# Will this change to a Trainium2 kernel pass its check?

The kernel runs 3 model parts in a row (gpt2xl, stablelm, starcoder3) on the 8 cores of one Trainium2 chip. It is written with Tile and Bass and kept as a source tree under src/, which a build step joins into one file. The check builds it, runs it in the instruction-level simulator with the race detector on, and compares the outputs with a reference. The source before the change passes.

## The change

~~~diff
--- a/src/gpt2xl/head24.py
+++ b/src/gpt2xl/head24.py
@@ -39,9 +39,10 @@
     p = cx.arena.tile("p24", [96, 768], BF16)
     sums, low = (cx.arena.tile("small", [96, 1], F32, i) for i in (7, 8))
     softmax.exponentials(cx, p, sums, s, 1.0, low)
+    yield from pause(2)
     nc.vector.reciprocal(sums, sums)
     nc.vector.tensor_scalar_mul(p, p, sums)
-    yield from pause(3)
+    yield
     pt = cx.arena.tile("pt24", [96, 8, 96], BF16)
     turned = cx.arena.bank("tr", [96, 8, 96], BF16)
     for r in range(8):
--- a/src/schedule.py
+++ b/src/schedule.py
@@ -57,10 +57,10 @@
         st.y0 = {j: cx.ex.boxes[f"y0_{j}"] if j < 2 else gathered[j - 2] for j in range(6)}
         st.y0T = cx.arena.tile("y0T", [128, 13, 96], BF16)
         weave(mlp_up.chunk(cx, st, "A"), (ln2.chunk(cx, st, "B"), 2))
-        plan2.down_loads(cx, st2)
         run_stages(mlp_down.tile(cx, st, "A", 0), mlp_down.tile(cx, st, "A", 1), mlp_up.local(cx, st, "B"))
         weave(mlp_up.chunk(cx, st, "B"), mlp_down.finish(cx, st, "A", (0, 1)))
-        plan3.query_loads(cx, st3, after=st.y0[1])
+        plan2.down_loads(cx, st2, after=st.y0[1])
+        plan3.query_loads(cx, st3)
         plan3.value_loads(cx, st3)
         cx.ex.open(tiles(cx, BOXES2), plan2.PUSHES + plan3.EARLY_PUSHES)
         run_stages(norm2.run(cx, st2, st.y0), gate_up.run(cx, st2))
@@ -68,6 +68,7 @@
         qkv3.rotation(cx, st3)
         cache.start(cx, st3)
         run_stages(down2.run(cx, st2, ("spec16", "spec8")), cache.run(cx, st3))
+        down2.scatter(cx, st2)
         plan3.o_loads(cx, st3, after=cx.ex.boxes["spec8"])
         cx.ex.open(tiles(cx, BOXES3) | {"y0_rest": gathered[:], "y1_gathered": gathered1[:]}, plan.LATE_PUSHES + plan2.LATE_PUSHES + plan3.PUSHES)
         third_layer(cx, st, st2, st3)
@@ -90,17 +91,17 @@
     ln2.start(cx, st)
     mlp_up.start(cx, st)
     weave(attention.tiles(cx, st, c), chain(head24.attend(cx, st), oproj.chunk(cx, st, "A")))
-    norm = ln2.chunk(cx, st, "A")
+    norm, project = ln2.chunk(cx, st, "A"), oproj.chunk(cx, st, "B")
     steps(norm, 3)
-    weave(norm, oproj.chunk(cx, st, "B"))
-    run_stages(mlp_up.local(cx, st, "A"))
+    steps(project, 1)
+    run_stages(norm, project, mlp_up.local(cx, st, "A"))
 def third_layer(cx, st, st2, st3):
     weave(norm3.run(cx, st3, st.y0[0]), mlp_down.tile(cx, st, "B", 2))
-    run_stages(qkv3.run(cx, st3))
-    run_stages(norm3.residual(cx, st3), output2.run(cx, st2, st.rows["A"]), mlp_down.tile(cx, st, "B", 3))
-    weave(chain(scores.queries(cx, st3), scores.new_keys(cx, st3), scores.run(cx, st3)), chain(mlp_down.tile(cx, st, "B", 4), mlp_down.tile(cx, st, "B", 5)))
-    weave(mix.run(cx, st3), mlp_down.finish(cx, st, "B", (2, 3)))
-    run_stages(mlp_down.finish(cx, st, "B", (4, 5)))
+    run_stages(norm3.residual(cx, st3), qkv3.run(cx, st3))
+    run_stages(output2.run(cx, st2, st.rows["A"]), mlp_down.tile(cx, st, "B", 3))
+    attend = chain(scores.queries(cx, st3), scores.new_keys(cx, st3), scores.run(cx, st3), mix.run(cx, st3))
+    weave(attend, chain(mlp_down.tile(cx, st, "B", 4), mlp_down.tile(cx, st, "B", 5)))
+    run_stages(mlp_down.finish(cx, st, "B", (2, 3)), mlp_down.finish(cx, st, "B", (4, 5)))
     run_stages(mix.columns(cx, st3), oproj3.run(cx, st3))
 def tiles(cx, boxes):
     return {n: cx.arena.tile("box_" + n, s, *(t or [BF16])) for n, (s, _, _, *t) in boxes.items()}
--- a/src/stablelm/down.py
+++ b/src/stablelm/down.py
@@ -2,11 +2,13 @@
 from src.common.context import BF16
 from src.stablelm.config import D, DOWN_CUT, KT_HID
 def run(cx, st, boxes):
-    for j in (0, 1):
-        part = down.new_part(cx, D)
+    st.part = [down.new_part(cx, D), down.new_part(cx, D)]
+    for j, part in enumerate(st.part):
         yield from down.partial_rows(cx, part, lambda k, r: st.hid[:r, k, 128 * j : 128 * j + 128], KT_HID, st.wdn, D, DOWN_CUT)
         if j == 0:
             for name, rows in zip(boxes, (slice(1, 33, 2), slice(33, 49, 2))):
                 cx.ex.gather_rows(cx.ex.boxes[name], part[rows, :])
+def scatter(cx, st):
+    for j, part in enumerate(st.part):
         cx.ex.scatter_rows(cx.ex.boxes[f"d2_{j}"], part)
 
--- a/src/stablelm/plan.py
+++ b/src/stablelm/plan.py
@@ -27,6 +27,6 @@
         cx.stream.load(t, pieces, after=after, short=True)
         st.parts.append(t)
         st.wgu += [t[:, k] for k in range(hi - lo)]
-def down_loads(cx, st):
-    st.wdn = Weights(cx, "wdn2", [D], [((), cx.ins["stablelm_w_down"][:, :])], FF_OWN, (3,), pad=False)
+def down_loads(cx, st, after):
+    st.wdn = Weights(cx, "wdn2", [D], [((), cx.ins["stablelm_w_down"][:, :])], FF_OWN, (3,), pad=False, after=after)
 
--- a/src/starcoder3/plan.py
+++ b/src/starcoder3/plan.py
@@ -10,12 +10,12 @@
     Region("wq3", 24 * OWN_COLS * 2, "mlpB", "l3a"), Region("wkv3", 24 * 64 * 2, "attn", "l3a"), Region("wo3", 24 * OWN_COLS * 2, "l3a", "l3c"),
     Region("kn", BLOCKS * 128 * 2, "l2b", "l3a", 6), Region("kT3", PAIRS * KEYS * 2, "l2b", "l3b"), Region("v3", BLOCKS * 128 * 2, "mlpB", "l3c", PAIRS),
     Region("rot", 256, "l2b", "l3b"), Region("sgn", 4, "l2b", "l3a"), Region("bo3", OWN_COLS * 2, "mlpB", "l3b"),
-    Region("x3T", 768, "l3a", "l3b"), Region("h3T", 1152, "l3a", "l3a"), Region("x3r", D * 2, "l3b", "l3b"), Region("x3o", OWN_COLS * 4, "l3b", "l3c"),
+    Region("x3T", 768, "l3a", "l3b"), Region("h3T", 1152, "l3a", "l3a"), Region("x3r", D * 2, "l3a", "l3b"), Region("x3o", OWN_COLS * 4, "l3a", "l3c"),
     *(Region("ln3" + n, size, "l3a", "l3a") for n, size in (("_c", 1536), ("_sq", 768), ("_t", 1536), ("_mean", 96), ("_rstd", 96), ("_bits", 96))),
     Region("q3T", 3 * TOKENS * 2, "l3a", "l3a"), Region("kv3T", TOKENS * 2, "l3a", "l3a"), Region("q3r", 448 * 2, "l3a", "l3b"),
     Region("qp", PAIRS * 32 * 2, "l3b", "l3b"), Region("kn3", PAIRS * 2, "l3b", "l3b"),
-    Region("p3", KEYS * 2, "l3b", "l3c", 2), Region("pt3", BLOCKS * 128 * 2, "l3c", "l3c", 2), Region("ptl", 256, "l3c", "l3c", 2),
-    Region("mix3", 144, "l3c", "l3c"), Region("mix3r", OWN_COLS * 2, "l3c", "l3c"), Region("m3T", 24 * TOKENS * 2, "l3c", "l3c"), Region("y2o", OWN_COLS * 2, "l3c", "l3c"), Region("y2c", 144, "l3c", "l3c", 2),
+    Region("p3", KEYS * 2, "l3b", "l3c", 2), Region("pt3", BLOCKS * 128 * 2, "l3b", "l3c", 2), Region("ptl", 256, "l3b", "l3c", 2),
+    Region("mix3", 144, "l3b", "l3c"), Region("mix3r", OWN_COLS * 2, "l3b", "l3c"), Region("m3T", 24 * TOKENS * 2, "l3c", "l3c"), Region("y2o", OWN_COLS * 2, "l3c", "l3c"), Region("y2c", 144, "l3c", "l3c", 2),
 ]
 EARLY_BOXES = {"spec16": ([128, Y1], "l2n", "l3a"), "spec8": ([64, Y1], "l2n", "l3a")}
 BOXES = {"q3": ([24, OWN_COLS], "l3a", "l3b"), "kv3": ([1, 3, 2, 8, 32], "l3a", "l3c"), "m3": ([24, 8, OWN_COLS], "l3a", "l3c"),
@@ -25,8 +25,8 @@
     v = {k[11:]: a for k, a in cx.ins.items() if k.startswith("starcoder3_")}
     return [("g3", [(0, 0, v["g_a"])]), ("b3", [(0, 0, v["b_a"])]), ("bq3", [(0, 0, v["b_q"])]), ("bkv3", [(0, 0, v["b_k"]), (0, 32, v["b_v"])]),
             *((n, [(0, 0, v[n][0]), (1, 0, v[n][0])]) for n in ("cos", "sin"))]
-def query_loads(cx, st, after):
-    st.wq = Weights(cx, "wq3", [OWN_COLS], [((), cx.ins["starcoder3_w_q"][:, :])], D, (12,), after=after)
+def query_loads(cx, st):
+    st.wq = Weights(cx, "wq3", [OWN_COLS], [((), cx.ins["starcoder3_w_q"][:, :])], D, (12,))
 def key_value_loads(cx, st, after):
     ins = cx.ins
     st.wkv = Weights(cx, "wkv3", [2, 32], [((i,), ins["starcoder3_" + n][:, :]) for i, n in enumerate(("w_k", "w_v"))], D, after=after)
~~~

## Review

In what order are loads, pushes, phases and stages issued in src/schedule.py?

~~~text
$ cat -n src/schedule.py | sed -n '1,80p'
1	from contextlib import ExitStack
2	from types import SimpleNamespace
3	from src.common.arena import Arena, Region, dtype_bytes
4	from src.common.consts import Consts, Vectors
5	from src.common.context import BF16, Context
6	from src.common.exchange import Exchange
7	from src.common.stream import Stream
8	from src.common.weave import by_hand, chain, run as run_stages, steps, weave
9	from src.gpt2xl import attention, head24, ln1, ln2, mlp_down, mlp_up, oproj, plan, qkv
10	from src.gpt2xl.config import D, STEPS
11	from src.stablelm import down as down2, gate_up, norm as norm2, output as output2, plan as plan2
12	from src.stablelm.config import D as D2
13	from src.starcoder3 import cache, mix, norm as norm3, oproj as oproj3, plan as plan3, qkv as qkv3, scores
14	PHASES = ["ln1", "qkv", "attn", "ob", "dn", "mlpB", "l2n", "l2a", "l2b", "l3a", "l3b", "l3c"]
15	RINGS = {"acc": [(0, 1), (1, 1)], "tr": [(2, 1)], "mix": [(3, 1)], "wide": [(4, 2), (6, 2)], "half": [(4, 1), (6, 1)],
16	         "quad": [(4, 1), (5, 1), (6, 1), (7, 1)], "odd": [(5, 1), (7, 1)], "triple": [(4, 3)], "pair": [(0, 2)]}
17	BOXES2 = plan2.BOXES | plan3.EARLY_BOXES
18	BOXES3 = plan.LATE_BOXES | plan3.BOXES
19	ALL_BOXES = plan.BOXES | plan.MIDDLE_BOXES | BOXES2 | BOXES3
20	COMMON = [
21	    Region("ones", 256, "ln1", "l3c"), Region("ident", 256, "ln1", "l3c"), Region("causal", 256, "ln1", "attn"),
22	    Region("stack16", 32, "ln1", "l3c"), Region("stack8", 32, "ln1", "l3c"), *(Region(f"vec{i}", 256, "ln1", "l3c") for i in range(4)), *(Region(f"vec{i}_rows", 128, "ln1", "qkv") for i in range(4)),
23	    *(Region("ln_" + n, b, "ln1", "mlpB", 4) for n, b in (("stats", 128), ("mv", 8), ("bits", 4), ("var", 4), ("low", 4))),
24	]
25	def run(tc, ins, outs):
26	    cx = Context(tc, ins, outs)
27	    cx.core, cx.parts, cx.lows = tc.nc.partition_id(), 0, 0
28	    with ExitStack() as stack:
29	        boxes = [Region("box_" + n, shape_bytes(s, *t), a, b) for n, (s, a, b, *t) in ALL_BOXES.items()]
30	        cx.arena = Arena(tc, stack, COMMON + plan.REGIONS + plan2.REGIONS + plan3.REGIONS + boxes, PHASES, RINGS)
31	        cx.stream = Stream(cx)
32	        layers(cx)
33	def layers(cx):
34	    nc = cx.nc
35	    st, st2, st3 = SimpleNamespace(x={}, x2={}, hid={}, sums={}, mix={}, rows={}), SimpleNamespace(wgu=[], parts=[]), SimpleNamespace()
36	    ln1.load(cx, st, ("own",), ("sync", "scalar"))
37	    ln1.load(cx, st, (0, 1))
38	    cx.consts, cx.vec = Consts(cx), Vectors()
39	    vectors = [cx.vec.load(cx, "vec0", plan.early_vectors(cx), "scalar")]
40	    plan.small_loads(cx, st)
41	    plan.qkv_loads(cx, st)
42	    ln1.load(cx, st, (2, 3, 4, 5))
43	    plan.last_head_loads(cx, st)
44	    plan.o_loads(cx, st)
45	    plan.up_loads(cx, st)
46	    ln1.start(cx, st)
47	    cx.ex = Exchange(cx)
48	    cx.ex.open(tiles(cx, plan.BOXES), plan.PUSHES)
49	    qkv.start(cx, st)
50	    oproj.start(cx, st)
51	    head24.start(cx, st)
52	    with by_hand(cx):
53	        first_half(cx, st, st2, st3, vectors)
54	        gathered = nc.dram_tensor("y0_gathered", [4, 128, D], BF16)
55	        gathered1 = nc.dram_tensor("y1_gathered", [2, 128, D2], BF16)
56	        cx.ex.open(tiles(cx, plan.MIDDLE_BOXES), plan.MIDDLE_PUSHES)
57	        st.y0 = {j: cx.ex.boxes[f"y0_{j}"] if j < 2 else gathered[j - 2] for j in range(6)}
58	        st.y0T = cx.arena.tile("y0T", [128, 13, 96], BF16)
59	        weave(mlp_up.chunk(cx, st, "A"), (ln2.chunk(cx, st, "B"), 2))
60	        plan2.down_loads(cx, st2)
61	        run_stages(mlp_down.tile(cx, st, "A", 0), mlp_down.tile(cx, st, "A", 1), mlp_up.local(cx, st, "B"))
62	        weave(mlp_up.chunk(cx, st, "B"), mlp_down.finish(cx, st, "A", (0, 1)))
63	        plan3.query_loads(cx, st3, after=st.y0[1])
64	        plan3.value_loads(cx, st3)
65	        cx.ex.open(tiles(cx, BOXES2), plan2.PUSHES + plan3.EARLY_PUSHES)
66	        run_stages(norm2.run(cx, st2, st.y0), gate_up.run(cx, st2))
67	        plan3.key_loads(cx, st3)
68	        qkv3.rotation(cx, st3)
69	        cache.start(cx, st3)
70	        run_stages(down2.run(cx, st2, ("spec16", "spec8")), cache.run(cx, st3))
71	        plan3.o_loads(cx, st3, after=cx.ex.boxes["spec8"])
72	        cx.ex.open(tiles(cx, BOXES3) | {"y0_rest": gathered[:], "y1_gathered": gathered1[:]}, plan.LATE_PUSHES + plan2.LATE_PUSHES + plan3.PUSHES)
73	        third_layer(cx, st, st2, st3)
74	    cx.ex.close()
75	def first_half(cx, st, st2, st3, vectors):
76	    a, b, c = STEPS
77	    ln1.statistics(cx, st)
78	    vectors += [cx.vec.load(cx, f"vec{i + 1}", v(cx)) for i, v in enumerate((plan.late_vectors, plan2.vectors, plan3.vectors))]
79	    cx.vec.turn(cx, vectors[0])
80	    run_stages(ln1.normalize(cx, st, a), ln1.columns(cx, st, a, "quad"), qkv.third_head(cx, st))
~~~

The schedule builds one Arena over PHASES and the Regions. How does the arena place regions and the slots of one region?

~~~text
$ cat -n src/common/arena.py | sed -n '1,80p'
1	import random
2	from dataclasses import dataclass
3	PARTITION_BYTES = 212_480
4	BANK_BYTES = 2048
5	@dataclass(frozen=True)
6	class Region:
7	    name: str
8	    bytes: int
9	    first: str
10	    last: str
11	    slots: int = 1
12	    @property
13	    def span(self):
14	        return -(-self.bytes // 32) * 32 * self.slots
15	def place(regions, live, rank):
16	    placed, offsets, top = [], {}, 0
17	    for r in sorted(regions, key=rank):
18	        a, b = live[r.name]
19	        at = 0
20	        for lo, hi, first, last in placed:
21	            if first <= b and a <= last and lo < at + r.span:
22	                at = max(at, hi)
23	        offsets[r.name] = at
24	        top = max(top, at + r.span)
25	        placed.append((at, at + r.span, a, b))
26	        placed.sort()
27	    return offsets, top
28	def fit(regions, phases, tries=400):
29	    live = {r.name: (phases.index(r.first), phases.index(r.last)) for r in regions}
30	    best = None
31	    for seed in range(tries):
32	        shake = random.Random(seed)
33	        weight = {r.name: r.span * (1 + (seed > 0) * shake.uniform(-0.6, 0.6)) for r in regions}
34	        offsets, top = place(regions, live, lambda r: (-weight[r.name], r.name))
35	        if best is None or top < best[1]:
36	            best = offsets, top
37	        if top <= PARTITION_BYTES:
38	            return best
39	    raise AssertionError(f"SBUF plan needs {best[1]} bytes per partition")
40	class Arena:
41	    def __init__(self, tc, stack, regions, phases, rings):
42	        self.regions = {r.name: r for r in regions}
43	        self.offsets, self.top = fit(regions, phases)
44	        self.sbuf = stack.enter_context(tc.sbuf_pool(name="arena", bufs=1))
45	        self.psum = stack.enter_context(tc.psum_pool(name="banks", bufs=1))
46	        self.rings, self.turn, self.made = rings, dict.fromkeys(rings, 0), 0
47	    def tile(self, name, shape, dtype, slot=0, at=0):
48	        r = self.regions[name]
49	        size = dtype_bytes(dtype)
50	        for n in shape[1:]:
51	            size *= n
52	        assert at + size <= r.bytes and slot < r.slots, (name, shape, at + size, r.bytes)
53	        self.made += 1
54	        where = self.offsets[name] + slot * (r.span // r.slots) + at
55	        return self.sbuf.tile(list(shape), dtype, offset=where, name=f"{name}_{self.made}", tag=f"{name}_{self.made}")
56	    def bank(self, ring, shape, dtype):
57	        runs = self.rings[ring]
58	        first, count = runs[self.turn[ring] % len(runs)]
59	        self.turn[ring] += 1
60	        size = dtype_bytes(dtype)
61	        for n in shape[1:]:
62	            size *= n
63	        assert size <= count * BANK_BYTES, (ring, shape)
64	        self.made += 1
65	        return self.psum.tile(list(shape), dtype, offset=first * BANK_BYTES, name=f"{ring}_{self.made}", tag=f"{ring}_{self.made}")
66	def dtype_bytes(dtype):
67	    return 4 if "32" in str(dtype) else 2
~~~

The change moves scatter_rows behind a later stage and the wdn2 loads behind the stages that stood between them and the wq3 loads. How does Exchange count pushes, gathers and scatters, and what waits on them?

~~~text
$ cat -n src/common/exchange.py | sed -n '1,80p'
1	from src.common.context import CORES
2	class Exchange:
3	    def __init__(self, cx):
4	        self.cx, self.boxes, self.opened, self.used = cx, {}, None, 0
5	    def open(self, boxes, pushes):
6	        self.close()
7	        self.boxes.update(boxes)
8	        self.opened = self.cx.tc.collective(replica_groups=[list(range(CORES))], shared_outs=list(boxes.values()), sems=pushes)
9	        self.cc, self.used = self.opened.__enter__(), 0
10	    def close(self):
11	        if self.opened:
12	            self.opened.__exit__(None, None, None)
13	    def push(self, dst, src, pattern, mode, **sizes):
14	        sem = self.cc.sems[self.used]
15	        self.used += 1
16	        inc = self.cc.remote_dma_broadcast_einops(dst, src, remote_sem=sem, sizes=sizes or None, **{mode: pattern})
17	        self.cc.wait_inc(sem, inc, acquire=[dst])
18	    def scatter_rows(self, dst, src):
19	        self.push(dst, src, "R (S a) c -> S (R a) c", "rearrange", S=CORES, a=src.shape[0] // CORES)
20	    def scatter_side(self, dst, src):
21	        self.push(dst, src, "R (S a) c -> S a R c", "rearrange", S=CORES, a=src.shape[0] // CORES)
22	    def gather_rows(self, dst, src):
23	        self.push(dst, src, "R a c -> S (R a) c", "repeat")
24	    def gather_side(self, dst, src):
25	        self.push(dst, src, "R a c -> S a R c", "repeat")
~~~

Two results: arena.bank hands out rings by turn, Exchange assigns semaphores by push order. Hazards named: SBUF sharing from widened Regions; PSUM banks shared among newly interleaved stages; push order against PUSHES once the d2 scatter moves; life of the part tiles. Which PUSHES, regions and boxes does src/stablelm/plan.py define?

~~~text
$ cat -n src/stablelm/plan.py | sed -n '1,40p'
1	from src.common.arena import Region
2	from src.common.context import BF16
3	from src.common.stream import Weights, tiled
4	from src.stablelm.config import D, FF_OWN, GATE, UP, WIDTH, Y0
5	EIGHT = ("core_a", "core_b", "hbm")
6	SHARDS = {"stablelm_w_gate": (None, EIGHT), "stablelm_w_up": (None, EIGHT), "stablelm_w_down": (EIGHT, None)}
7	REGIONS = [
8	    Region("wgu", 16 * WIDTH * 2, "attn", "l2a"), Region("wdn2", 6 * D * 2, "mlpB", "l2b"),
9	    Region("n2", 3200, "l2n", "l2n", 2), Region("h2T", 16 * 192 * 2, "l2n", "l2a"),
10	    Region("silu", 768, "l2a", "l2a", 2), Region("hid2", 6 * 256 * 2, "l2a", "l2b"),
11	    Region("y1T", 1024, "l3b", "l3c"), Region("y1r", 4096, "l3b", "l3c"),
12	]
13	BOXES = {"d2_0": ([128, D], "l2n", "l3c"), "d2_1": ([128, D], "l2n", "l3c")}
14	PUSHES, LATE_PUSHES = 2, 2
15	def vectors(cx):
16	    return [(n + "2", [(0, 0, v[:Y0]), (25, 0, v[Y0 + 384 :]), (26, 0, v[Y0 : Y0 + 384])]) for n in "gb" for v in [cx.ins[f"stablelm_{n}_m"]]]
17	def gate_up_loads(cx, st, parts, after=None):
18	    for lo, hi in ((4 * p, 4 * p + 4) for p in parts):
19	        t = cx.arena.tile("wgu", [128, hi - lo, WIDTH], BF16, at=lo * WIDTH * 2)
20	        pieces = []
21	        for name, at in (("w_gate", GATE), ("w_up", UP)):
22	            w, out = cx.ins["stablelm_" + name], slice(at, at + FF_OWN)
23	            if lo < 12:
24	                pieces += tiled(t[:, :, out], w[128 * lo : 128 * hi], 128 * (hi - lo))
25	            else:
26	                pieces += [(t[0:64, 0, out], w[1536:Y0]), (t[64:128, 0, out], w[Y0 + 384 :])] + tiled(t[:, 1:4, out], w[Y0 : Y0 + 384], 384)
27	        cx.stream.load(t, pieces, after=after, short=True)
28	        st.parts.append(t)
29	        st.wgu += [t[:, k] for k in range(hi - lo)]
30	def down_loads(cx, st):
31	    st.wdn = Weights(cx, "wdn2", [D], [((), cx.ins["stablelm_w_down"][:, :])], FF_OWN, (3,), pad=False)
~~~

The exchange lines showed semaphores taken by push order. Which boxes, pushes and loads does src/starcoder3/plan.py define?

~~~text
$ cat -n src/starcoder3/plan.py | sed -n '1,60p'
1	from src.common.arena import Region
2	from src.common.context import BF16
3	from src.common.stream import Weights
4	from src.starcoder3.config import BLOCKS, D, HEAD, KEYS, OWN_COLS, PAIRS, TOKENS, Y1
5	EIGHT = ("core_a", "core_b", "hbm")
6	SHARDS = {"starcoder3_" + n: s for n, s in {
7	    "w_q": (None, EIGHT), "b_q": (EIGHT,), "w_k": (None, EIGHT), "b_k": (EIGHT,), "w_v": (None, EIGHT), "b_v": (EIGHT,),
8	    "k_past": (EIGHT, None, None, None), "v_past": (EIGHT, None, None, None), "w_o": (None, EIGHT), "b_o": (EIGHT,)}.items()}
9	REGIONS = [
10	    Region("wq3", 24 * OWN_COLS * 2, "mlpB", "l3a"), Region("wkv3", 24 * 64 * 2, "attn", "l3a"), Region("wo3", 24 * OWN_COLS * 2, "l3a", "l3c"),
11	    Region("kn", BLOCKS * 128 * 2, "l2b", "l3a", 6), Region("kT3", PAIRS * KEYS * 2, "l2b", "l3b"), Region("v3", BLOCKS * 128 * 2, "mlpB", "l3c", PAIRS),
12	    Region("rot", 256, "l2b", "l3b"), Region("sgn", 4, "l2b", "l3a"), Region("bo3", OWN_COLS * 2, "mlpB", "l3b"),
13	    Region("x3T", 768, "l3a", "l3b"), Region("h3T", 1152, "l3a", "l3a"), Region("x3r", D * 2, "l3b", "l3b"), Region("x3o", OWN_COLS * 4, "l3b", "l3c"),
14	    *(Region("ln3" + n, size, "l3a", "l3a") for n, size in (("_c", 1536), ("_sq", 768), ("_t", 1536), ("_mean", 96), ("_rstd", 96), ("_bits", 96))),
15	    Region("q3T", 3 * TOKENS * 2, "l3a", "l3a"), Region("kv3T", TOKENS * 2, "l3a", "l3a"), Region("q3r", 448 * 2, "l3a", "l3b"),
16	    Region("qp", PAIRS * 32 * 2, "l3b", "l3b"), Region("kn3", PAIRS * 2, "l3b", "l3b"),
17	    Region("p3", KEYS * 2, "l3b", "l3c", 2), Region("pt3", BLOCKS * 128 * 2, "l3c", "l3c", 2), Region("ptl", 256, "l3c", "l3c", 2),
18	    Region("mix3", 144, "l3c", "l3c"), Region("mix3r", OWN_COLS * 2, "l3c", "l3c"), Region("m3T", 24 * TOKENS * 2, "l3c", "l3c"), Region("y2o", OWN_COLS * 2, "l3c", "l3c"), Region("y2c", 144, "l3c", "l3c", 2),
19	]
20	EARLY_BOXES = {"spec16": ([128, Y1], "l2n", "l3a"), "spec8": ([64, Y1], "l2n", "l3a")}
21	BOXES = {"q3": ([24, OWN_COLS], "l3a", "l3b"), "kv3": ([1, 3, 2, 8, 32], "l3a", "l3c"), "m3": ([24, 8, OWN_COLS], "l3a", "l3c"),
22	         "y2": ([24, 8, OWN_COLS], "l3a", "l3c")}
23	EARLY_PUSHES, PUSHES = 2, 2 + 1 + 1
24	def vectors(cx):
25	    v = {k[11:]: a for k, a in cx.ins.items() if k.startswith("starcoder3_")}
26	    return [("g3", [(0, 0, v["g_a"])]), ("b3", [(0, 0, v["b_a"])]), ("bq3", [(0, 0, v["b_q"])]), ("bkv3", [(0, 0, v["b_k"]), (0, 32, v["b_v"])]),
27	            *((n, [(0, 0, v[n][0]), (1, 0, v[n][0])]) for n in ("cos", "sin"))]
28	def query_loads(cx, st, after):
29	    st.wq = Weights(cx, "wq3", [OWN_COLS], [((), cx.ins["starcoder3_w_q"][:, :])], D, (12,), after=after)
30	def key_value_loads(cx, st, after):
31	    ins = cx.ins
32	    st.wkv = Weights(cx, "wkv3", [2, 32], [((i,), ins["starcoder3_" + n][:, :]) for i, n in enumerate(("w_k", "w_v"))], D, after=after)
33	def cache_pieces(dst, cache, i):
34	    src = cache[i // 2, i % 2].rearrange("(p b) e -> p b e", b=BLOCKS)
35	    return [(dst[:, a:b], src[:, a:b]) for a, b in ((0, 4), (4, 8), (8, 11))]
36	def key_loads(cx, st):
37	    st.kn = [cx.arena.tile("kn", [128, BLOCKS, HEAD], BF16, i) for i in range(PAIRS)]
38	    for i, k in enumerate(st.kn):
39	        cx.stream.load(k, cache_pieces(k, cx.ins["starcoder3_k_past"], i))
40	def value_loads(cx, st):
41	    st.v = [cx.arena.tile("v3", [128, BLOCKS, HEAD], BF16, i) for i in range(PAIRS)]
42	    for i in range(PAIRS):
43	        cx.stream.load(st.v[i], cache_pieces(st.v[i], cx.ins["starcoder3_v_past"], i))
44	    st.bo = cx.arena.tile("bo3", [TOKENS, OWN_COLS], BF16)
45	    cx.stream.load(st.bo, [(st.bo, cx.ins["starcoder3_b_o"][:].partition_broadcast(TOKENS))])
46	def o_loads(cx, st, after):
47	    st.wo = Weights(cx, "wo3", [OWN_COLS], [((), cx.ins["starcoder3_w_o"][:, :])], D, (12,), after=after)
~~~

The schedule joins plan.REGIONS and the PUSHES of src/gpt2xl/plan.py. What are they, and what is the life of the regions and boxes of src/gpt2xl/plan.py?

~~~text
$ cat -n src/gpt2xl/plan.py | sed -n '1,80p'
1	import numpy as np
2	from src.common.arena import Region
3	from src.common.context import BF16, F32
4	from src.common.stream import Weights
5	from src.gpt2xl.config import CHUNKS, D, FF_LOCAL, FF_OWN, LAST_HEAD, QKV, own_span, span
6	LN2_PHASES = {"A": ("attn", "attn"), "B": ("ob", "ob")}
7	REGIONS = [
8	    Region("x", 3200, "ln1", "qkv", 5), Region("n", 3200, "ln1", "qkv", 3), Region("xo", 3200, "ln1", "qkv"), Region("no", 3200, "ln1", "qkv"),
9	    Region("hT", 19968, "ln1", "qkv"), Region("hTo", 2496, "ln1", "qkv"), Region("xbT", 4992, "ln1", "attn"),
10	    Region("w3", 14976, "ln1", "qkv"), Region("w2", 3328, "ln1", "qkv"), Region("w24", 4992, "ln1", "qkv"), Region("wo", 41600, "ln1", "attn"),
11	    Region("wup", 19968, "ln1", "mlpB"), Region("wupL", 6656, "ln1", "dn"),
12	    Region("wdn", 19200, "attn", "l3c"), Region("wdnL", 6400, "attn", "l3c"),
13	    Region("qk", 1536, "ln1", "attn", 5), Region("v", 2304, "ln1", "attn"),
14	    Region("p", 1536, "qkv", "attn", 3), Region("pt", 1536, "qkv", "attn", 2), Region("mixr", 384, "qkv", "attn", 2),
15	    Region("small", 32, "ln1", "l3c", 9),
16	    Region("p24", 1536, "attn", "attn"), Region("pt24", 1536, "attn", "attn"),
17	    Region("kvr", 256, "qkv", "attn"), Region("q24", 192, "ln1", "attn"), Region("k24", 1536, "ln1", "attn"),
18	    Region("mask24", 1536, "ln1", "attn"), Region("keys24", 3072, "ln1", "ln1"), Region("tok24", 4, "ln1", "ln1"),
19	    Region("mixT", 2496, "ln1", "attn"), Region("h2o", 2496, "attn", "dn"),
20	    Region("hidA", 3072, "ob", "dn"), Region("hidB", 6144, "mlpB", "l3c"), Region("hidL", 384, "attn", "l3c"),
21	    Region("part", 4096, "dn", "l3c", 2), Region("xd", 4992, "attn", "l3c"),
22	    Region("y0T", 2496, "dn", "l3c"), Region("y0r", 3200, "dn", "l3c"), Region("y0rB", 3200, "l3b", "l3c", 2),
23	    Region("bv", 384, "ln1", "qkv"), Region("bkv", 256, "ln1", "qkv"),
24	    Region("ln2A_x", 4 * 13 * 32, "attn", "attn"), Region("ln2B_x", 4 * 13 * 64, "attn", "ob"),
25	    *(Region("ln2" + c + s, n * own_span(c)[1] * 13, *LN2_PHASES[c]) for c in CHUNKS for s, n in (("_t", 4), ("_sq", 2))),
26	    *(Region("ln2" + c + s, 4 * own_span(c)[1], *LN2_PHASES[c]) for c in CHUNKS for s in ("_mean", "_rstd", "_bits")),
27	]
28	BOXES = {"stats1": ([128, 6, 2], "ln1", "qkv", F32), "kv24": ([96, 8, 128], "ln1", "attn"), "mix": ([128, 8, QKV], "ln1", "attn"), "h2A": ([128, 8, 13, 32], "ln1", "ob")}
29	MIDDLE_BOXES = {"stats2": ([128, 2, 2], "ob", "l2n", F32), "h2B": ([128, 8, 13, 64], "ob", "mlpB"), **{f"part{j}": ([128, D], "ob", "dn") for j in (0, 1)},
30	                "y0_0": ([128, D], "ob", "l3a"), "y0_1": ([128, D], "ob", "l2n")}
31	LATE_BOXES = {f"part{j}": ([128, D], "l3a", "l3c") for j in range(2, 6)}
32	PUSHES, MIDDLE_PUSHES, LATE_PUSHES = 1 + 1 + 6 + 1, 1 + 2 + 2 + 1, 8
33	def early_vectors(cx):
34	    v = {k[7:]: a for k, a in cx.ins.items() if k.startswith("gpt2xl_")}
35	    q, k = v["b_q"], v["b_k"]
36	    return [("g_a", [(0, 0, v["g_a"])]), ("b_a", [(0, 0, v["b_a"])]), ("q01", [(0, 0, q[cx.own(0, QKV, 128)])]), ("k01", [(0, 0, k[cx.own(0, QKV, 128)])]),
37	            ("q2", [(0, 0, q[cx.own(128, QKV, 64)]), (1, 0, k[cx.own(128, QKV, 64)])]), ("q24", [(0, 0, q[LAST_HEAD:])]), ("b_o", [(0, 0, v["b_o"])])]
38	def late_vectors(cx):
39	    v = {k[7:]: a for k, a in cx.ins.items() if k.startswith("gpt2xl_")}
40	    return [*((n, [(0, 0, v[n])]) for n in ("g_m", "b_m", "b_down")), ("b_up", [(0, 0, v["b_up"][cx.own(0, FF_OWN, FF_OWN)])]),
41	            ("b_upL", [(0, 0, v["b_up"][8 * FF_OWN :])])]
42	def small_loads(cx, st):
43	    ins, load = cx.ins, cx.stream.load
44	    st.bv = cx.arena.tile("bv", [128, QKV], BF16)
45	    load(st.bv, [(st.bv, ins["gpt2xl_b_v"][cx.own(0, QKV, QKV)].partition_broadcast(128))], ("scalar",))
46	    st.bkv = cx.arena.tile("bkv", [96, 2, 64], BF16)
47	    load(st.bkv, [(st.bkv[:, i], ins["gpt2xl_" + n][LAST_HEAD:].partition_broadcast(96)) for i, n in enumerate(("b_k", "b_v"))], ("scalar",))
48	    numbers = np.array([[128 * j + 16 * c + a for j in range(6) for a in range(16)] for c in range(8)], np.float32)
49	    table = cx.nc.inline_tensor(numbers, "own_tokens")
50	    st.tok24 = cx.arena.tile("tok24", [96, 1], F32)
51	    load(st.tok24, [(st.tok24, table[cx.own(0, 1, 1), :].rearrange("o p -> p o"))], ("scalar",))
52	def qkv_loads(cx, st):
53	    names, ins = ("w_q", "w_k", "w_v"), cx.ins
54	    st.w3 = Weights(cx, "w3", [3, QKV], [((i,), ins["gpt2xl_" + n][:, cx.own(0, QKV, QKV)]) for i, n in enumerate(names)], D, (6,))
55	def last_head_loads(cx, st):
56	    names, ins = ("w_q", "w_k", "w_v"), cx.ins
57	    st.w24 = Weights(cx, "w24", [3, 64], [((i,), ins["gpt2xl_" + n][:, LAST_HEAD:]) for i, n in enumerate(names)], D)
58	def o_loads(cx, st):
59	    st.wo = Weights(cx, "wo", [D], [((), cx.ins["gpt2xl_w_o"])], D, (3, 6, 9))
60	def up_loads(cx, st):
61	    up = cx.ins["gpt2xl_w_up"]
62	    st.wup = Weights(cx, "wup", [FF_OWN], [((), up[:, cx.own(0, FF_OWN, FF_OWN)])], D, (6,))
63	    st.wupL = Weights(cx, "wupL", [FF_LOCAL], [((), up[:, 8 * FF_OWN :])], D)
64	def down_loads(cx, st):
65	    down = cx.ins["gpt2xl_w_down"]
66	    st.wdn = Weights(cx, "wdn", [D], [((), down[cx.own(0, FF_OWN, FF_OWN), :])], FF_OWN, (3,))
67	    st.wdnL = Weights(cx, "wdnL", [D], [((), down[8 * FF_OWN :, :])], FF_LOCAL)
~~~

The Exchange lines do not show who pushes, and Arena.bank does not show who takes which ring. Where does src/ make pushes and take banks?

~~~text
$ grep -rnE 'ex\.(scatter|gather|push)|arena\.bank\(' src
src/starcoder3/mix.py:5:    mix = cx.arena.bank("mix", [128, PAIRS, GROUP], F32)
src/starcoder3/mix.py:8:        turned = cx.arena.bank("wide", [128, BLOCKS, rows], BF16)
src/starcoder3/mix.py:13:        last = cx.arena.bank("tr", [1, rows], BF16)
src/starcoder3/mix.py:25:    turned = cx.arena.bank("tr", [24, 3, HEAD], BF16)
src/starcoder3/mix.py:30:    cx.ex.gather_side(cx.ex.boxes["m3"], rows)
src/starcoder3/mix.py:34:    turned = cx.arena.bank("tr", [128, 3, 8, 24], BF16)
src/starcoder3/norm.py:7:    x = cx.arena.bank("acc", [128, 16, TOKENS], F32)
src/starcoder3/norm.py:19:    turned = cx.arena.bank("wide", [TOKENS, Y1], BF16)
src/starcoder3/cache.py:9:        turned = cx.arena.bank("wide", [128, BLOCKS, 128], BF16)
src/starcoder3/scores.py:5:    turned = cx.arena.bank("tr", [128, 3, 24], BF16)
src/starcoder3/scores.py:16:    acc = cx.arena.bank("tr", [128, PAIRS], F32)
src/starcoder3/scores.py:22:    acc = cx.arena.bank("tr", [128, PAIRS], F32)
src/starcoder3/scores.py:30:        s = cx.arena.bank("triple", [128, KEYS], F32)
src/starcoder3/qkv.py:14:    acc = cx.arena.bank("mix", [128, 4, TOKENS], F32)
src/starcoder3/qkv.py:24:    turned = cx.arena.bank("acc", [TOKENS, 448], F32)
src/starcoder3/qkv.py:30:    cx.ex.scatter_rows(cx.ex.boxes["q3"], rows[:, :OWN_COLS])
src/starcoder3/qkv.py:31:    cx.ex.push(cx.ex.boxes["kv3"], rows[:, OWN_COLS:], "R (S t u) (i c) -> S u t i R c", "rearrange", S=8, t=3, u=1, i=2, c=32)
src/starcoder3/oproj.py:6:    acc = cx.arena.bank("mix", [128, 3, TOKENS], F32)
src/starcoder3/oproj.py:14:    turned = cx.arena.bank("acc", [TOKENS, 3, HEAD], F32)
src/starcoder3/oproj.py:20:    cx.ex.gather_side(box, y)
src/common/down.py:8:        acc = cx.arena.bank("acc", [128, cut], F32)
src/common/down.py:22:    turned = cx.arena.bank("wide", [n, out.shape[1]], BF16)
src/common/consts.py:49:        turned = cx.arena.bank("tr", [128, n // 2], F32)
src/common/norms.py:24:    cx.ex.push(box, mv, "R (j a) c -> S (R a) j c", "repeat", j=p // 16, a=16)
src/common/norms.py:41:        turned = cx.arena.bank(ring, [128, len(ks), tokens], BF16)
src/common/norms.py:63:    total = arena.bank("odd", [128, n], F32)
src/common/norms.py:72:    var = arena.bank("odd", [128, n], F32)
src/gpt2xl/ln2.py:17:    cx.ex.gather_side(cx.ex.boxes["h2" + name].rearrange("p r k c -> p r (k c)"), st.h2o[:, 13 * o : 13 * (o + n)])
src/gpt2xl/head24.py:18:    acc = cx.arena.bank("acc", [96, 2, 64], F32)
src/gpt2xl/head24.py:22:    cx.ex.gather_side(cx.ex.boxes["kv24"], rows.rearrange("p i c -> p (i c)"))
src/gpt2xl/head24.py:23:    acc = cx.arena.bank("acc", [64, 96], F32)
src/gpt2xl/head24.py:30:    turned = cx.arena.bank("tr", [64, 8, 96], BF16)
src/gpt2xl/head24.py:35:    s = cx.arena.bank("pair", [96, 768], F32)
src/gpt2xl/head24.py:46:    turned = cx.arena.bank("tr", [96, 8, 96], BF16)
src/gpt2xl/head24.py:51:    mix = cx.arena.bank("acc", [64, 96], F32)
src/gpt2xl/attention.py:11:    u.s = cx.arena.bank("wide" if u.n > 512 else "half", [128, u.n], F32)
src/gpt2xl/attention.py:22:    turned = cx.arena.bank("tr", [128, u.j + 1, 128], BF16)
src/gpt2xl/attention.py:29:        st.mix[u.j] = cx.arena.bank("mix", [128, HEADS_OWN, HEAD], F32)
src/gpt2xl/attention.py:38:        cx.ex.scatter_side(box, out.rearrange("p h e -> p (h e)"))
src/gpt2xl/mlp_down.py:11:    cx.ex.scatter_rows(cx.ex.boxes[f"part{j}"], part)
(54 lines in all)
~~~

The push list shows no push in cache.py, so spec16, spec8, d2_0, d2_1 keep that order. The mix stage moves ahead of mlp_down.finish. Which regions and banks does mix.py use in run and in columns?

~~~text
$ cat -n src/starcoder3/mix.py | sed -n '1,50p'
1	from src.common import evac, mm
2	from src.common.context import BF16, F32
3	from src.starcoder3.config import BLOCKS, GROUP, HEAD, OWN_COLS, PAIRS, PAST, ROUNDS, SEQS, TOKENS
4	def run(cx, st):
5	    mix = cx.arena.bank("mix", [128, PAIRS, GROUP], F32)
6	    for n, pairs in enumerate(ROUNDS):
7	        p, rows = st.p[n], 32 * len(pairs)
8	        turned = cx.arena.bank("wide", [128, BLOCKS, rows], BF16)
9	        for b in range(BLOCKS):
10	            mm.transpose(cx, turned[:, b], p[:, 128 * b : 128 * b + 128])
11	        pt = cx.arena.tile("pt3", [128, BLOCKS, rows], BF16, n)
12	        evac.copy(cx, pt, turned)
13	        last = cx.arena.bank("tr", [1, rows], BF16)
14	        mm.transpose(cx, last, p[:, PAST : PAST + 1])
15	        ptl = cx.arena.tile("ptl", [1, rows], BF16, n)
16	        evac.copy(cx, ptl, last)
17	        yield
18	        for at, i in enumerate(pairs):
19	            cols = slice(32 * at, 32 * at + GROUP)
20	            v_new = cx.ex.boxes["kv3"][:, i // 2, 1, 4 * (i % 2) : 4 * (i % 2) + 4, :].rearrange("u r c -> u (r c)")
21	            mm.accumulate(cx, mix[:, i], [(st.v[i][:, b], pt[:, b, cols]) for b in range(BLOCKS)] + [(v_new, ptl[:, cols])])
22	    yield
23	    mixT = cx.arena.tile("mix3", [128, 3, PAIRS, 4], BF16)
24	    evac.copy(cx, mixT, mix.rearrange("e i (h r) -> e h i r", h=3))
25	    turned = cx.arena.bank("tr", [24, 3, HEAD], BF16)
26	    for h in range(3):
27	        mm.transpose(cx, turned[:, h], mixT[:, h].rearrange("e i r -> e (i r)"))
28	    rows = cx.arena.tile("mix3r", [24, OWN_COLS], BF16)
29	    evac.copy(cx, rows, turned.rearrange("t h e -> t (h e)"))
30	    cx.ex.gather_side(cx.ex.boxes["m3"], rows)
31	    yield
32	def columns(cx, st):
33	    box = cx.ex.boxes["m3"]
34	    turned = cx.arena.bank("tr", [128, 3, 8, 24], BF16)
35	    for h in range(3):
36	        for s in range(8):
37	            mm.transpose(cx, turned[:, h, s], box[:, s, HEAD * h : HEAD * h + HEAD])
38	    st.mT = cx.arena.tile("m3T", [128, 3, 8, TOKENS], BF16)
39	    for h in range(3):
40	        out = st.mT[:, h].rearrange("e r (s t) -> e s t r", t=SEQS)
41	        evac.copy(cx, out, turned[:, h].rearrange("e s (t r) -> e s t r", t=SEQS))
42	    yield
~~~

The down stage now creates both parts before its loop. How does new_part pick slots, and which banks and yields does common/down.py use?

~~~text
$ cat -n src/common/down.py | sed -n '1,50p'
1	from src.common import evac, mm
2	from src.common.context import BF16, F32
3	def new_part(cx, width):
4	    cx.parts += 1
5	    return cx.arena.tile("part", [128, width], BF16, cx.parts % 2)
6	def partial_rows(cx, part, hid, kt, weights, width, cut):
7	    for lo in range(0, width, cut):
8	        acc = cx.arena.bank("acc", [128, cut], F32)
9	        mm.accumulate(cx, acc, [(hid(k, r), weights[k][:r, lo : lo + cut]) for k, _, r in kt])
10	        evac.copy(cx, part[:, lo : lo + cut], acc)
11	        yield
12	def sum_in_columns(cx, out, first, boxes, stacks, columns):
13	    nc = cx.nc
14	    for m, col, n in columns:
15	        for i, (lhsT, rhs, rows) in enumerate(first(m)):
16	            nc.tensor.matmul(out[rows, m, :], lhsT, rhs, start=i == 0 or rows.start > 0, stop=True, skip_group_check=True)
17	        for i, ((box, at), stack) in enumerate(zip(boxes, stacks)):
18	            cols = slice(at, at + stack.shape[1])
19	            nc.tensor.matmul(out[:n, m, cols], box[:, col : col + n], stack, start=False, stop=True, skip_group_check=True)
20	def columns_to_rows(cx, out, x, columns):
21	    n = x.shape[2]
22	    turned = cx.arena.bank("wide", [n, out.shape[1]], BF16)
23	    for m, col, rows in columns:
24	        mm.transpose(cx, turned[:, col : col + rows], x[:rows, m, :])
25	    half = out.shape[1] // 2
26	    evac.copy(cx, out[:, :half], turned[:, :half], act=True)
27	    evac.copy(cx, out[:, half:], turned[:, half:], act=False)
~~~

The residual stage moves ahead of qkv3. What does norm.py of starcoder3 allocate, read and hold in its run and residual?

~~~text
$ cat -n src/starcoder3/norm.py | sed -n '1,40p'
1	from src.common import down, evac, mm, norms
2	from src.common.context import ALU, BF16, F32
3	from src.stablelm.config import COLUMNS, y0_columns
4	from src.starcoder3.config import D, EPS, KT, OWN_COLS, TOKENS, Y1
5	def run(cx, st, y0):
6	    nc, c = cx.nc, cx.consts
7	    x = cx.arena.bank("acc", [128, 16, TOKENS], F32)
8	    residual = lambda m: [(y0[0:48, col : col + n], c.ident[0:48, 1:48:2], slice(base, base + n)) for col, n, base in y0_columns(m)]
9	    boxes = [(cx.ex.boxes["spec16"], 0), (cx.ex.boxes["spec8"], 16)]
10	    down.sum_in_columns(cx, x, residual, boxes, [c.stack16, c.stack8], COLUMNS)
11	    st.x = cx.arena.tile("x3T", [128, 16, TOKENS], BF16)
12	    evac.copy(cx, st.x, x, act=False)
13	    yield
14	    st.h = cx.arena.tile("h3T", [128, 24, TOKENS], BF16)
15	    work = cx.arena.tile("ln3_c", [128, 16, TOKENS], F32)
16	    yield from norms.columns(cx, st.h, st.x, work, KT, D, EPS, cx.vec("g3", 0, 24), cx.vec("b3", 0, 24), "ln3")
17	def residual(cx, st):
18	    nc = cx.nc
19	    turned = cx.arena.bank("wide", [TOKENS, Y1], BF16)
20	    for m, col, n in COLUMNS:
21	        mm.transpose(cx, turned[:, col : col + n], st.x[:, m, :])
22	    rows = cx.arena.tile("x3r", [TOKENS, D], BF16)
23	    evac.copy(cx, rows[:, :Y1], turned)
24	    evac.copy(cx, rows[:, Y1:], turned[:, : D - Y1])
25	    st.xo = cx.arena.tile("x3o", [TOKENS, OWN_COLS], F32)
26	    nc.vector.tensor_tensor(st.xo, rows[:, cx.own(0, OWN_COLS, OWN_COLS)], st.bo, ALU.add)
27	    yield
~~~

norm.py lines 17 to 27 need st.x and st.bo, and copy into rows with evac.copy. The triple ring is used in scores.run, which mix.run now follows inside one chain. Where are the yields and the last uses of the triple tiles?

~~~text
$ cat -n src/starcoder3/scores.py | sed -n '1,50p'
1	from src.common import evac, mm, softmax
2	from src.common.context import BF16, F32
3	from src.starcoder3.config import HEAD, KEYS, PAIRS, PAST, ROUNDS, SCALE
4	def queries(cx, st):
5	    turned = cx.arena.bank("tr", [128, 3, 24], BF16)
6	    for h in range(3):
7	        mm.transpose(cx, turned[:, h], cx.ex.boxes["q3"][:, HEAD * h : HEAD * h + HEAD])
8	    st.qp = cx.arena.tile("qp", [128, PAIRS, 32], BF16)
9	    cx.nc.gpsimd.memset(st.qp, 0.0)
10	    for h in range(3):
11	        out = st.qp[:, :, 4 * h : 4 * h + 4].rearrange("e (t v) r -> e v r t", v=2)
12	        evac.copy(cx, out, turned[:, h].rearrange("e (v r t) -> e v r t", v=2, r=4))
13	    yield
14	def new_keys(cx, st):
15	    kv, one = cx.ex.boxes["kv3"], cx.consts.ones[0:1, 0:1]
16	    acc = cx.arena.bank("tr", [128, PAIRS], F32)
17	    for i in range(PAIRS):
18	        row = kv[:, i // 2, 0, 4 * (i % 2) : 4 * (i % 2) + 4, :].rearrange("u r c -> u (r c)")
19	        cx.nc.tensor.matmul(acc[:, i : i + 1], row, one, start=True, stop=True)
20	    keys = cx.arena.tile("kn3", [128, PAIRS], BF16)
21	    evac.copy(cx, keys, acc)
22	    acc = cx.arena.bank("tr", [128, PAIRS], F32)
23	    cx.nc.tensor.matmul(acc, st.rot, keys, start=True, stop=True)
24	    evac.copy(cx, st.kT[:, :, PAST], acc)
25	    yield
26	def run(cx, st):
27	    st.p = []
28	    for n, pairs in enumerate(ROUNDS):
29	        rows = 32 * len(pairs)
30	        s = cx.arena.bank("triple", [128, KEYS], F32)
31	        for at, i in enumerate(pairs):
32	            for lo in range(0, KEYS, 512):
33	                hi = min(KEYS, lo + 512)
34	                cx.nc.tensor.matmul(s[32 * at : 32 * at + 32, lo:hi], st.qp[:, i], st.kT[:, i, lo:hi], start=True, stop=True)
35	        p = cx.arena.tile("p3", [rows, KEYS], BF16, n)
36	        low, sums = (cx.arena.tile("small", [rows, 1], F32, 2 * n + q) for q in (0, 1))
37	        softmax.exponentials(cx, p, sums, s[:rows], SCALE, low)
38	        cx.nc.vector.reciprocal(sums, sums)
39	        cx.nc.vector.tensor_scalar_mul(p, p, sums)
40	        st.p.append(p)
41	        yield
~~~

scores finishes triple before mix takes wide. Left open: SBUF room in l3a, where x3r and x3o now lie with wq3, kn and the l3a boxes. Which values do D, Y1, KEYS, OWN_COLS, BLOCKS, PAIRS and TOKENS have?

~~~text
$ grep -rnE '^[A-Z0-9_, ]*\b(D|D2|Y0|Y1|KEYS|PAST|OWN_COLS|BLOCKS|PAIRS|TOKENS|WIDTH|FF_OWN|QKV|HEAD)\b.* = ' src
src/starcoder3/config.py:1:TOKENS, D, OWN_COLS, Y1 = 24, 3072, 384, 2048
src/starcoder3/config.py:2:SEQS, PAST, HEAD, GROUP = 3, 1408, 128, 12
src/starcoder3/config.py:3:KEYS = PAST + 1
src/starcoder3/config.py:4:BLOCKS = PAST // 128
src/starcoder3/config.py:5:PAIRS = 2 * SEQS
src/gpt2xl/config.py:2:TOKENS, D, HEAD, FF = 768, 1600, 64, 6400
src/gpt2xl/config.py:4:QKV = HEADS_OWN * HEAD
src/gpt2xl/config.py:6:FF_OWN, FF_LOCAL = 768, 256
src/stablelm/config.py:2:TOKENS, D, FF_OWN, EPS = 192, 2048, 704, 1e-6
src/stablelm/config.py:3:Y0 = 1600
src/stablelm/config.py:15:WIDTH = UP + FF_OWN
~~~

The values are D 3072, Y1 2048, KEYS 1409, BLOCKS 11, PAIRS 6, OWN_COLS 384, TOKENS 24. With them the l3a regions and boxes sum to about 207968 of 212480 bytes, so the sum fits, while the placement of fit over up to 400 seeds was not computed and stays open. Does the check accept the change?

## Verdict

1. Change: head24 moves a pause; the A norm ends before oproj B takes wide; the wdn2 loads take the guard of wq3; the d2 scatters follow cache.run; mix.run joins the attention chain.
2. Pushes: cache.py makes none, so the order stays spec16, spec8, d2_0, d2_1. new_part alternates two slots, and the next part is made after the scatters.
3. PSUM: mix.run uses mix, wide and tr, while the woven down tiles use acc. The triple tiles are finished before mix.run begins.
4. Lives: x3r and x3o start in l3a; pt3, ptl, mix3 and mix3r in l3b, as their new places need. m3T is made in columns, after them. y0_1 lives to l2n.
5. The risk that weighs most is SBUF room. The l3a terms sum to about 207968 of 212480 bytes, x3r 6144 and x3o 1536 included. The sum fits; the greedy placement was not worked out and stays open, but likely succeeds.

Forecast: passes.

## The check

~~~text
tile_stack_gpt2xl_stablelm_starcoder3.py: 37 modules, 1265 lines
Relative error of output 0 in the simulator: 3.837e-03
Relative error of output 1 in the simulator: 5.464e-03
Relative error of output 2 in the simulator: 6.046e-03
1 passed
~~~

## What the pass rests on

The check passed, so the open point of placement came out in the change's favour. A candidate for a break is the pair of slots behind st.part, as both parts stay live up to the scatters. What does the Tile page say of placed tiles on shared bytes?

~~~text
$ grep -rnE 'offset=|released|[Dd]eadlock|overlap' docs/trainium-docs/programming-models/02-tile.md
(library or docs, not printed)
~~~

Where does the library describe offset and overlapping tiles?

~~~text
$ grep -rnE 'offset=|overlapping|earlier tile|placed' lib/concourse/tile_rust.pyi
(library or docs, not printed)
~~~

The page says that the first write of a placed tile waits for the last use of tiles written earlier on its bytes, so two parts in one slot would likely only wait for a scatter. A better candidate is the bank order in first_half: wide covers banks 4 to 5 or 6 to 7, odd is 5 or 7. Does the build refuse a y that is begun before both odd tiles of the norm?

The change steps oproj chunk B once, up to its transposes, and finishes the A norm before chunk B opens its wide tile y. Chunk B's y covers banks 4 and 5 or 6 and 7; the norm's total and var take 5 and 7 in turn. With y begun first, one of them shares a bank with y: its PE matmuls wait for the last use of y, while the rest of y's matmuls stand behind them on PE, whose written order is kept. The scheduler should stop with a deadlock.

~~~diff
--- a/src/schedule.py
+++ b/src/schedule.py
@@ -92,8 +92,8 @@
     mlp_up.start(cx, st)
     weave(attention.tiles(cx, st, c), chain(head24.attend(cx, st), oproj.chunk(cx, st, "A")))
     norm, project = ln2.chunk(cx, st, "A"), oproj.chunk(cx, st, "B")
-    steps(norm, 3)
-    steps(project, 1)
+    steps(norm, 1)
+    steps(project, 2)
     run_stages(norm, project, mlp_up.local(cx, st, "A"))
 def third_layer(cx, st, st2, st3):
     weave(norm3.run(cx, st3, st.y0[0]), mlp_down.tile(cx, st, "B", 2))
~~~

A deadlock at the build is likely: Tile's scheduler should report that a norm matmul into an odd bank, or its tile slot, waits for the wide tile of oproj chunk B, whose later matmuls stand behind it on PE.

~~~text
tile_stack_gpt2xl_stablelm_starcoder3.py: 37 modules, 1265 lines
E   concourse.bass_interp.DeadlockException: Deadlock detected!
E   Tile v3_311_2315 (needed by I-3969, InstRemoteWaitInc from src/common/stream.py:13) is waiting for a slot of tag 'v3_311' (without tag= or offset=, a tile's tag is its name) of pool 'arena' (bufs=1); live tiles on the bytes of that tag's free slots: wupL_26_270.
E   Tile v3_310_2314 (needed by I-3964, InstRemoteWaitInc from src/common/stream.py:13) is waiting for a slot of tag 'v3_310' (without tag= or offset=, a tile's tag is its name) of pool 'arena' (bufs=1); live tiles on the bytes of that tag's free slots: wupL_26_270.
E   Tile hid2_326_2419 (needed by I-2420, InstMemset from src/stablelm/gate_up.py:7) is waiting for a slot of tag 'hid2_326' (without tag= or offset=, a tile's tag is its name) of pool 'arena' (bufs=1); live tiles on the bytes of that tag's free slots: wup_24_255, wup_25_261.
E   Tile kn_339_2625 (needed by I-3989, InstRemoteWaitInc from src/common/stream.py:13) is waiting for a slot of tag 'kn_339' (without tag= or offset=, a tile's tag is its name) of pool 'arena' (bufs=1); live tiles on the bytes of that tag's free slots: wgu_178_1074, wo_23_242.
E   Tile kn_340_2626 (needed by I-3994, InstRemoteWaitInc from src/common/stream.py:13) is waiting for a slot of tag 'kn_340' (without tag= or offset=, a tile's tag is its name) of pool 'arena' (bufs=1); live tiles on the bytes of that tag's free slots: wgu_178_1074.
E   Tile kn_341_2627 (needed by I-3999, InstRemoteWaitInc from src/common/stream.py:13) is waiting for a slot of tag 'kn_341' (without tag= or offset=, a tile's tag is its name) of pool 'arena' (bufs=1); live tiles on the bytes of that tag's free slots: wgu_178_1074.
E   Tile kn_342_2628 (needed by I-4004, InstRemoteWaitInc from src/common/stream.py:13) is waiting for a slot of tag 'kn_342' (without tag= or offset=, a tile's tag is its name) of pool 'arena' (bufs=1); live tiles on the bytes of that tag's free slots: wgu_178_1074.
E   Tile kn_343_2629 (needed by I-4009, InstRemoteWaitInc from src/common/stream.py:13) is waiting for a slot of tag 'kn_343' (without tag= or offset=, a tile's tag is its name) of pool 'arena' (bufs=1); live tiles on the bytes of that tag's free slots: wgu_178_1074, wgu_179_1082.
E   Tile kn_344_2630 (needed by I-4014, InstRemoteWaitInc from src/common/stream.py:13) is waiting for a slot of tag 'kn_344' (without tag= or offset=, a tile's tag is its name) of pool 'arena' (bufs=1); live tiles on the bytes of that tag's free slots: wgu_179_1082.
E   Tile v3_312_2316 (needed by I-3974, InstRemoteWaitInc from src/common/stream.py:13) is waiting for a slot of tag 'v3_312' (without tag= or offset=, a tile's tag is its name) of pool 'arena' (bufs=1); live tiles on the bytes of that tag's free slots: wupL_26_270.
E   Tile wq3_307_2307 (needed by I-3949, InstRemoteWaitInc from src/common/stream.py:13) is waiting for a slot of tag 'wq3_307' (without tag= or offset=, a tile's tag is its name) of pool 'arena' (bufs=1); live tiles on the bytes of that tag's free slots: ln2A_x_240_1514, xbT_126_803.
E   Tile odd_248_1609 (needed by I-1610, InstMatmult from src/common/mm.py:4) is waiting for a slot of tag 'odd_248' (without tag= or offset=, a tile's tag is its name) of pool 'banks' (bufs=1); live tiles on the bytes of that tag's free slots: wide_244_1537.
E   If tiles on the same bytes must be live at the same time, give one of them other bytes, for example with offset= or a larger ring window.
Core 0 deadlocked waiting for tile slot v3_311_2315 (space=SB, bytes=360448, tag=Some("v3_311_arena_102")) in I-3969
Core 0 deadlocked waiting for tile slot v3_310_2314 (space=SB, bytes=360448, tag=Some("v3_310_arena_102")) in I-3964
Core 0 deadlocked waiting for tile slot hid2_326_2419 (space=SB, bytes=393216, tag=Some("hid2_326_arena_102")) in I-2420
Core 0 deadlocked waiting for tile slot kn_339_2625 (space=SB, bytes=360448, tag=Some("kn_339_arena_102")) in I-3989
Core 0 deadlocked waiting for tile slot kn_340_2626 (space=SB, bytes=360448, tag=Some("kn_340_arena_102")) in I-3994
Core 0 deadlocked waiting for tile slot kn_341_2627 (space=SB, bytes=360448, tag=Some("kn_341_arena_102")) in I-3999
Core 0 deadlocked waiting for tile slot kn_342_2628 (space=SB, bytes=360448, tag=Some("kn_342_arena_102")) in I-4004
Core 0 deadlocked waiting for tile slot kn_343_2629 (space=SB, bytes=360448, tag=Some("kn_343_arena_102")) in I-4009
Core 0 deadlocked waiting for tile slot kn_344_2630 (space=SB, bytes=360448, tag=Some("kn_344_arena_102")) in I-4014
Core 0 deadlocked waiting for tile slot v3_312_2316 (space=SB, bytes=360448, tag=Some("v3_312_arena_102")) in I-3974
Core 0 deadlocked waiting for tile slot wq3_307_2307 (space=SB, bytes=1179648, tag=Some("wq3_307_arena_102")) in I-3949
Core 0 deadlocked waiting for tile slot odd_248_1609 (space=PSUM, bytes=262144, tag=Some("odd_248_banks_105")) in I-1610
(cores stuck: [0]; every core's waits and its program are in check.log)
1 failed
~~~

## Why

In src/schedule.py the changed first_half finishes the A norm before oproj chunk B begins its wide tile y. Ring wide covers banks 4 and 5 or 6 and 7, ring odd 5 or 7. The try began y after one norm step and stopped at the build: odd_248, needed by a matmul from src/common/mm.py:4, found wide_244 live on its bytes. That bears out this bank order, with y's later matmuls written behind that one. The two runs do not isolate the moved loads, the d2 scatters, the widened regions or the head24 pause. The SBUF placement, left open in the verdict, is settled by the pass. The source before the change and the changed version, which began both odd tiles of the A norm before chunk B's y, passed; the try, which began y before both, failed.

Read before the verdict: src/schedule.py:1-80, src/common/arena.py:1-80, src/common/exchange.py:1-80, src/stablelm/plan.py:1-40, src/starcoder3/plan.py:1-60, src/gpt2xl/plan.py:1-80, src/starcoder3/mix.py:1-50, src/common/down.py:1-50, src/starcoder3/norm.py:1-40, src/starcoder3/scores.py:1-50.
